# Will this change to a Trainium2 kernel pass its check?

The kernel runs 3 model parts in a row (gpt2xl, stablelm, starcoder3) on the 8 cores of one Trainium2 chip. It is written with Tile and Bass and kept as a source tree under src/, which a build step joins into one file. The check builds it, runs it in the instruction-level simulator with the race detector on, and compares the outputs with a reference. The source before the change passes.

## The change

~~~diff
--- a/src/common/exchange.py
+++ b/src/common/exchange.py
@@ -26,7 +26,7 @@
                               dma_engine_mask=peer.peer_dma_mask)
             else:
                 cc.wait_entry_barrier(synchronizes=[out])
-                cc.wait_inc(sem, sum(p.peer_dma_mask.bit_count() for p in peers), acquire=[out])
+                cc.wait_inc(sem, sum(p.peer_dma_mask.bit_count() for p in peers), acquire=[out[1:8]])
         m.nc.sync.dma_start(out[0], src)
 def opened(m, outs, sems):
     return m.tc.collective(replica_groups=CHIP, sems=sems, shared_outs=outs)
--- a/src/gpt2xl/exchanges.py
+++ b/src/gpt2xl/exchanges.py
@@ -5,7 +5,7 @@
         hi = lo + 16 * (blocks[1] - blocks[0])
         x.scatter(m.mixown[lo:hi, :, :], m.mix[half][:, blocks[0]:blocks[1], :], "R (S a) i f -> S (i a) R f")
 def gather_h2(m, x):
-    for dst, src in zip(m.h2T, (m.h2own[:, 0, 0:c.CUT], m.h2own[:, 0, c.CUT:], m.h2own[:, 1])):
+    for dst, src in zip(m.h2T, (m.h2own[:, 1, 0:c.CUT], m.h2own[:, 1, c.CUT:], m.h2own[:, 0])):
         x.gather(dst.rearrange("p r k t -> p r (k t)"), src.rearrange("p k t -> p (k t)"), "R p f -> S p R f")
 def scatter_part(m, x, b):
     x.scatter(m.recv[b], m.part[b % 2], "R (S a) n -> S (R a) n")
--- a/src/gpt2xl/plan.py
+++ b/src/gpt2xl/plan.py
@@ -3,9 +3,9 @@
 def place(m):
     p = m.arena.place
     m.hT = [p(f"hT{h}", "D", h * 9984, [128, c.KT, c.HALF]) for h in range(2)]
-    tiles = ((0, c.CUT), (5376, c.KT - c.CUT), (9984, c.KT))
+    tiles = ((9984, c.CUT), (15360, c.KT - c.CUT), (0, c.KT))
     m.h2T = [p(f"h2T{i}", "D", at, [128, 8, n, 48]) for i, (at, n) in enumerate(tiles)]
-    m.recv = [p(f"recv{b}", "D", b * 3200, [128, c.D]) for b in range(c.BLOCKS)]
+    m.recv = [p(f"recv{b}", "D", at, [128, c.D]) for b, at in enumerate((9984, 13184, 0, 3200, 6400, 9600))]
     m.wqk = [p(f"wqk{i}", "E", 3328 * i, [128, c.KT, 128]) for i in range(3)]
     m.wv = p("wv", "E", 9984, [128, c.KT, 192])
     m.w24 = p("w24", "E", 14976, [128, c.KT, 192])
--- a/src/gpt2xl/up.py
+++ b/src/gpt2xl/up.py
@@ -2,7 +2,7 @@
 from src.gpt2xl import config as c
 ACT = mybir.ActivationFunctionType
 def tokens(m, half, k):
-    if half:
+    if not half:
         return m.h2T[2][:, :, k, :]
     return m.h2T[0][:, :, k, :] if k < c.CUT else m.h2T[1][:, :, k - c.CUT, :]
 def leave(m, s, half, f, bank, read):
@@ -13,12 +13,12 @@
     mark = m.act.tick(m.nc.scalar.activation(dst, src, ACT.Gelu_apprx_tanh, bias=m.cols1[:, 56 + f:57 + f]))
     bank.freed = (mark,)
     s.last(m.act, bank.f32, hid, m.cols1)
-def run(m, s, half, banks, after_first=None):
-    for group in ((0, 1, 2, 3), (4, 5, 6)) if not half else [(f,) for f in range(c.FT)]:
+def run(m, s, half, banks, groups, after_first=None):
+    for group in groups:
         marks = {}
         for ks in (range(c.CUT), range(c.CUT, c.KT)):
             for f in group:
-                bank = banks[(c.FT * half + f) % len(banks)]
+                bank = banks[f % len(banks)]
                 w = m.wup[:, :, 128 * f:128 * f + 128] if f < 6 else m.wup6
                 if not ks[0]:
                     m.pe.wait(*bank.freed)
@@ -26,10 +26,10 @@
                     inst = m.nc.tensor.matmul(bank.f32[:, 0:c.HALF], w[:, k, :], tokens(m, half, k), start=k == 0, stop=k == c.KT - 1)
                 marks[f] = m.pe.tick(inst)
                 s.last(m.pe, bank.f32, m.wup if f < 6 else m.wup6)
-            s.last(m.pe, *(m.h2T[2:] if half else m.h2T[0:1 + (ks[0] > 0)]))
+            s.last(m.pe, *(m.h2T[0:1 + (ks[0] > 0)] if half else m.h2T[2:]))
             if after_first and ks[0]:
                 after_first(marks[group[0]])
                 after_first = None
         for f in group:
-            leave(m, s, half, f, banks[(c.FT * half + f) % len(banks)], marks[f])
+            leave(m, s, half, f, banks[f % len(banks)], marks[f])
 
--- a/src/schedule.py
+++ b/src/schedule.py
@@ -59,11 +59,9 @@
     def loads_of_the_next(mark):
         weights(m, s, [(m.wd2, "stablelm_w_down")], mark)
         hidden2.up_weights(m, s)
-        keys3.load(m, s, m.V3, "v_past")
-    with section(m, "up0") as s:
-        up.run(m, s, 0, m.bank[0:4], loads_of_the_next)
+        down2.load_selectors(m, s)
     with section(m, "up1") as s:
-        up.run(m, s, 1, m.bank[0:4])
+        up.run(m, s, 1, m.bank[0:4], ((0, 1, 2, 3), (4, 5, 6)), loads_of_the_next)
 def block(m, x, b, banks, before=None):
     with section(m, f"down{b}") as s:
         if before:
@@ -72,81 +70,90 @@
     exchanges.scatter_part(m, x, b)
 def gpt2xl_down(m, x):
     low, high = m.bank[0:4], m.bank[4:8]
-    block(m, x, 0, high, lambda s: project3.load(m, s))
-    block(m, x, 1, low, lambda s: down2.load_selectors(m, s))
-    block(m, x, 2, high)
-    centred = {}
-    def sums(s):
+    block(m, x, 0, high)
+    block(m, x, 1, low)
+    with section(m, "up0") as s:
+        up.run(m, s, 0, high, [(f,) for f in range(4)])
         mark = finish.run(m, s, (0, 1), low, c2.STATS, enter2.statistics(m, s))
-        centred[0] = enter2.centre(m, s, mark)
-    block(m, x, 3, low, sums)
-    with section(m, "turn2") as s:
-        enter2.turn(m, s, centred[0], m.bank[0])
+        centred = enter2.centre(m, s, mark)
+        up.run(m, s, 0, high, [(f,) for f in range(4, 7)])
+        enter2.turn(m, s, centred, low[0])
     enter2.gather(m, x)
     exchanges.send_y0(m, x)
-    block(m, x, 4, high, lambda s: project3.key_value_weights(m, s))
-    block(m, x, 5, low)
 def ahead(m, x):
+    low, high = m.bank[0:4], m.bank[4:8]
+    block(m, x, 5, high)
+    block(m, x, 2, low, lambda s: project3.load(m, s))
     with section(m, "ahead") as s:
+        ready = ahead2.hidden(m, s, m.bank[4:7])
+        first = ahead2.down(m, s, 0, (m.bank[7], m.bank[0]), ready)
+        second = ahead2.down(m, s, 1, m.bank[1:3], ready)
+        first(s)
+    enter3.gather_parts(m, x, 0)
+    with section(m, "ahead_b") as s:
+        second(s)
+    enter3.gather_parts(m, x, 1)
+    block(m, x, 3, high, lambda s: enter3.selectors(m, s))
+    block(m, x, 4, low)
+    m.todo.add(hidden2.units(m, m.bank[5:8]) + down2.units(m, (m.bank[7], m.bank[5], m.bank[6])))
+def starcoder3_enter(m, x):
+    with section(m, "rows3") as s:
+        mark = enter3.sums(m, s, m.bank[4])
         weights(m, s, [(m.wo3, "starcoder3_w_o")])
+        m.todo.fill(s)
+        mark = enter3.spread(m, s, mark, m.bank[0])
+        m.todo.fill(s)
+        mark = enter3.centre(m, s, mark, m.bank[0])
+        h3 = enter3.turn(m, s, mark, m.bank[1])
         wide = lambda name: m.ins["starcoder3_" + name][None, :].partition_broadcast(24)
         m.stream.load(s, m.b3w, [(m.b3w[:, a:a + n], wide(name)) for a, name, n in ((0, "b_q", 384), (384, "b_k", 32), (416, "b_v", 32))])
-        ready = ahead2.hidden(m, s, m.bank[4:7])
-        ahead2.down(m, s, 0, (m.bank[7], m.bank[0]), ready)
-    enter3.gather_parts(m, x, 0)
-    with section(m, "ahead_b") as s:
-        ahead2.down(m, s, 1, m.bank[1:3], ready)
-    enter3.gather_parts(m, x, 1)
-    m.todo.add(hidden2.units(m, m.bank[5:8]) + down2.units(m, (m.bank[7], m.bank[5], m.bank[6])))
+        project3.run(m, s, h3, m.bank[2])
+def starcoder3_wait(m, x):
+    project3.scatter(m, x)
+    down2.scatter_a(m, x)
     with section(m, "finish_b") as s:
+        m.todo.fill(s, 2)
+        finish.run(m, s, (2, 3, 4, 5), m.bank[0:4], c1.CHUNKS)
         m.todo.fill(s, 3)
-        finish.run(m, s, (2, 3, 4, 5), m.bank[0:4], c1.CHUNKS)
-        enter3.selectors(m, s)
-        m.todo.fill(s, 4)
-def starcoder3_enter(m, x):
-    down2.scatter_a(m, x)
     exchanges.gather_rest(m, x)
-    with section(m, "rows3") as s:
-        mark = enter3.sums(m, s, m.bank[4])
-        enter3.own_columns(m, s, mark)
+    exchanges.store_y0(m)
+    with section(m, "own3") as s:
+        enter3.own_columns(m, s)
         m.stream.load(s, m.bo3w, [(m.bo3w, m.ins["starcoder3_b_o"][None, :].partition_broadcast(24))])
-        m.todo.fill(s)
-        mark = enter3.centre(m, s, enter3.spread(m, s, mark, m.bank[0]), m.bank[0])
-        m.todo.fill(s)
-        project3.run(m, s, enter3.turn(m, s, mark, m.bank[1]), m.bank[2])
-    project3.scatter(m, x)
-    exchanges.store_y0(m)
-    with section(m, "wait3") as s:
-        m.todo.fill(s, 6)
-        m.todo.flush(s)
-    assert not m.todo.units
-    for n in range(2):
-        down2.scatter_b(m, x, n)
+        m.todo.fill(s, 3)
 def starcoder3_attend(m, x):
     past, new = m.bank[1:3], m.bank[3]
     with section(m, "scores3") as s:
+        turned = rotary3.key(m, s)
+        views, marks = scores3.past_scores(m, s, rotary3.query(m, s, m.bank[0]), past)
+        m.todo.fill(s)
+        new_mark = scores3.new_scores(m, s, rotary3.key_columns(m, s, m.bank[4], turned), new)
+        m.todo.flush(s)
         m.act.tick(m.nc.scalar.activation(m.warm, m.minus_half, mybir.ActivationFunctionType.Exp))
         s.last(m.act, m.warm, m.minus_half)
-        turned = rotary3.key(m, s)
-        views, marks = scores3.past_scores(m, s, rotary3.query(m, s, m.bank[0]), past)
-        new_mark = scores3.new_scores(m, s, rotary3.key_columns(m, s, m.bank[4], turned), new)
-        m.sp.wait(new_mark)
+        keys3.load(m, s, m.V3, "v_past", new_mark)
     exchanges.store_rest(m)
     with section(m, "values3") as s:
         mark = scores3.minus_max(m, s, views, marks, new_mark, new, past, m.bank[0])
+        m.todo.fill(s)
         marks = scores3.exponentials(m, s, views, mark, new, past)
-        values3.run(m, s, marks, m.bank[4], m.bank[5])
+        m.todo.fill(s, 3)
+        values3.run(m, s, marks, m.bank[4], m.bank[0])
+        m.todo.flush(s)
     values3.gather(m, x)
-    with section(m, "finish2") as s:
-        down2.finish(m, s, m.bank[0])
+    for n in range(2):
+        down2.scatter_b(m, x, n)
+    with section(m, "warm3") as s:
         warm.keep(m, s, m.bank[7], 8)
-    down2.send(m, x)
 def starcoder3_leave(m, x):
     with section(m, "output3") as s:
         output3.run(m, s, m.bank[6])
     output3.gather(m, x)
+    with section(m, "finish2") as s:
+        down2.finish(m, s, m.bank[0])
+    down2.send(m, x)
+    output3.store(m)
     down2.store(m)
-    output3.store(m)
 def phase(m, sems, outs, *stages):
     with exchange.opened(m, outs, sems) as cc:
         x = exchange.Phase(m, cc)
@@ -163,6 +170,7 @@
     phase(m, 5, [m.mixown, m.K24, m.V24], gpt2xl_attention)
     phase(m, 3, m.h2T, gpt2xl_middle)
     gpt2xl_up(m)
-    phase(m, 13, [*m.recv, m.h1T, m.y0all, m.p16, m.p8], gpt2xl_down, ahead)
-    phase(m, 12, [m.recvA, m.recvB, m.q72, m.kn, m.vn, m.mixall, m.y0rest, m.y1a, m.y1b, m.y2], starcoder3_enter, starcoder3_attend, starcoder3_leave)
+    phase(m, 5, [*m.recv[0:2], m.h1T, m.y0all], gpt2xl_down)
+    phase(m, 8, [*m.recv[2:6], m.p16, m.p8], ahead, starcoder3_enter)
+    phase(m, 12, [m.recvA, m.recvB, m.q72, m.kn, m.vn, m.mixall, m.y0rest, m.y1a, m.y1b, m.y2], starcoder3_wait, starcoder3_attend, starcoder3_leave)
 
--- a/src/stablelm/ahead.py
+++ b/src/stablelm/ahead.py
@@ -34,6 +34,8 @@
     chains = [[(m.hidA[0:c.frows(f), f, :], m.wd2[0:c.frows(f), f, a:a + 512], 0) for f in range(c.FT)] + residual(m, slice(0, 64), a)
               for a in (1024 * n, 1024 * n + 512)]
     outs, mark = gemm.beside(m, s, c.NA, 512, banks, chains, ready[0], later={3: ready[1]})
-    for g, line in enumerate((m.dve, m.act)):
-        flip.copied(m, s, line, m.partA[n][:, 512 * g:512 * g + 512], outs[g], mark, banks[g])
+    def follow(s):
+        for g, line in enumerate((m.dve, m.act)):
+            flip.copied(m, s, line, m.partA[n][:, 512 * g:512 * g + 512], outs[g], mark, banks[g])
+    return follow
 
--- a/src/stablelm/enter.py
+++ b/src/stablelm/enter.py
@@ -27,7 +27,7 @@
     m.dve.wait(mark)
     for j in range(2):
         part = ps.rearrange("p (k j a) -> p j k a", k=16, j=2)[:, j]
-        tmp = m.gained[:, j, :].rearrange("p (k a) -> p k a", k=16)
+        tmp = m.gained.rearrange("p (k a) -> p k a", k=16)
         mark = m.dve.tick(nc.vector.tensor_tensor(tmp, part, gain, ALU.mult))
         m.dve.wait(mark)
         mark = m.dve.tick(nc.vector.tensor_tensor(m.h1own[j], tmp, bias, ALU.add))
--- a/src/stablelm/plan.py
+++ b/src/stablelm/plan.py
@@ -7,14 +7,14 @@
     m.wgu = p("wgu", "C", 40960, [128, c.KT, 128])
     m.wd2 = p("wd2", "A", 0, [128, c.FT, c.D])
     m.sel = p("sel", "G", 14976, [96, c.NA + c.NB])
-    m.xhatl = p("xhatl", "D", 2048, [96, c.D])
-    m.gained = p("gained", "D", 0, [128, 2, 256], F32)
+    m.xhatl = p("xhatl", "E", 8192, [96, c.D])
+    m.gained = p("gained", "E", 12288, [128, 256], F32)
     m.h1own = [p(f"h1own{j}", "G", 13952 + 512 * j, [128, c.KT, 16]) for j in range(2)]
-    m.h1T = p("h1T", "F", 11136, [128, 16, 256])
-    m.siluA = p("siluA", "F", 3072, [128, c.FT, c.NA], F32)
+    m.h1T = p("h1T", "E", 0, [128, 16, 256])
+    m.siluA = p("siluA", "F", 11136, [128, c.FT, c.NA], F32)
     m.hidA = p("hidA", "B", 41504, [128, c.FT, c.NA])
     m.partA = [p(f"partA{n}", "F", 2048 * n, [64, c.D // 2]) for n in range(2)]
-    m.recvA = p("recvA", "F", 4736, [64, c.D])
+    m.recvA = p("recvA", "F", 12672, [64, c.D])
     m.hid2 = p("hid2", "G", 0, [128, c.FT, c.NB])
     m.silu = [p(f"silu{i}", "G", 1536 + 512 * i, [128, c.NB], F32) for i in range(2)]
     m.part2 = [p(f"part2{n}", "B", 2048 * n, [128, 1024]) for n in range(2)]
--- a/src/starcoder3/enter.py
+++ b/src/starcoder3/enter.py
@@ -7,10 +7,10 @@
     x.gather(m.p16[:, 1024 * n:1024 * n + 1024], m.partA[n][1:33:2, :], "R p n -> S (R p) n")
     x.gather(m.p8[64 * n:64 * n + 64, :], m.partA[n][33:49:2, :], "R p n -> S (R p) n")
 def selectors(m, s):
-    src = m.ident.rearrange("p (g t) -> p g t", g=4).unsqueeze(2).to_broadcast([128, 4, 4, 32])
-    mark = m.dve.tick(m.nc.vector.tensor_copy(m.spread.rearrange("p g (h t) -> p g h t", h=4), src))
-    s.last(m.dve, m.spread, m.ident)
-    return mark
+    for n, to in enumerate(m.spread):
+        src = m.ident[:, 64 * n:64 * n + 64].rearrange("p (g t) -> p g t", g=2).unsqueeze(2).to_broadcast([128, 2, 4, 32])
+        m.dve.tick(m.nc.vector.tensor_copy(to.rearrange("p g (h t) -> p g h t", h=4), src))
+    s.last(m.dve, *m.spread, m.ident)
 def sums(m, s, bank):
     m.pe.wait(*bank.freed)
     for g in range(4):
@@ -37,9 +37,9 @@
     at = 0
     for g, n in enumerate((2, 2, 1, 1)):
         out, src = bank.f32[:, at:at + 6 * n].rearrange("p (i n) -> p i n", n=6), m.st3.unsqueeze(1).to_broadcast([128, n, 6])
-        inst, at = m.nc.tensor.matmul(out, m.spread[:, g, :], src, start=not g, stop=False, skip_group_check=True), at + 6 * n
+        inst, at = m.nc.tensor.matmul(out, m.spread[g // 2][:, g % 2, :], src, start=not g, stop=False, skip_group_check=True), at + 6 * n
     mark = m.pe.tick(inst)
-    s.last(m.pe, m.spread, m.st3, bank.f32)
+    s.last(m.pe, *m.spread, m.st3, bank.f32)
     return mark
 def centre(m, s, mark, bank):
     m.dve.wait(mark)
@@ -48,8 +48,8 @@
     s.last(m.dve, m.mv3, bank.f32)
     root, _ = norm.scales(m, s, m.mv3, c.EPS, mark, bias=False)
     return norm.centred(m, s, m.dve, m.xhat3, m.x3, m.mv3, root)
-def own_columns(m, s, ready):
-    whole = m.stream.load(s, m.x3w, [(m.x3w[:, 512 * g:512 * g + 512], m.x3[c.tokens(g % 4), :]) for g in range(6)], ready, reads=(m.x3,))
+def own_columns(m, s):
+    whole = m.stream.load(s, m.x3w, [(m.x3w[:, 512 * g:512 * g + 512], m.x3[c.tokens(g % 4), :]) for g in range(6)], reads=(m.x3,))
     m.stream.load(s, m.x3own, [(m.x3own, m.x3w[:, bass.ds(m.pid * 384, 384)])], whole, reads=(m.x3w,))
 def turn(m, s, ready, bank):
     nc = m.nc
--- a/src/starcoder3/plan.py
+++ b/src/starcoder3/plan.py
@@ -6,10 +6,10 @@
     m.Kn = p("Kn", "E", 0, [128, c.PAIRS, c.NJ, 128])
     m.V3 = p("V3", "E", 0, [128, c.PAIRS, c.NJ, 128])
     m.w3 = p("w3", "B", 0, [128, c.KT, 448])
-    m.w3s = p("w3s", "F", 0, [128, 2, c.KT, 32])
+    m.w3s = p("w3s", "E", 13312, [128, 2, c.KT, 32])
     m.b3w = p("b3w", "B", 42272, [24, 448])
-    m.p16 = p("p16", "D", 0, [128, c.DIN])
-    m.p8 = p("p8", "D", 4096, [128, c.DIN // 2])
+    m.p16 = p("p16", "D", 12800, [128, c.DIN])
+    m.p8 = p("p8", "D", 16896, [128, c.DIN // 2])
     m.wo3 = p("wo3", "B", 21504, [128, c.KT, 384])
     m.gb3 = p("gb3", "K", 1408, [128, 12, 4])
     m.stage3 = p("stage3", "H", 1024, [12, 512])
@@ -19,41 +19,41 @@
 def enter(m, p):
     m.x3w = m.nc.dram_tensor("x3w", [c.T, c.D], BF16)[:, :]
     m.arena.whole[m.x3w.tensor.name] = m.x3w
+    m.x3 = p("x3", "D", 12800, [128, 512])
+    m.xhat3 = p("xhat3", "D", 13824, [128, 512])
+    m.gained3 = p("gained3", "D", 14848, [128, c.KT, 24], F32)
+    m.h3T = p("h3T", "D", 17152, [128, c.KT, 24])
+    m.spread = [p("spread0", "G", 13952, [128, 2, 128], F32), p("spread1", "D", 18944, [128, 2, 128], F32)]
+    m.st3 = p("st3", "K", 1952, [128, 6], F32)
+    m.mv3 = p("mv3", "K", 2272, [128, 4], F32)
+    m.q3 = p("q3", "B", 0, [24, 448], F32)
+    m.q3low = p("q3low", "B", 1792, [24, 448], F32)
+def attention(m, p):
+    m.q72 = p("q72", "F", 16768, [72, 128], F32)
+    m.kn = p("kn", "F", 17280, [3, 256], F32)
+    m.vn = p("vn", "F", 18304, [3, 256], F32)
+    m.mixall = p("mixall", "B", 39936, [128, 8, 72])
+    m.y2 = p("y2", "E", 0, [24, 8, 384])
+    m.y3low = p("y3low", "H", 3712, [24, 384], F32)
     m.y3 = p("y3", "D", 0, [24, 384])
     m.x3own = p("x3own", "D", 1024, [24, 384])
-    m.gained3 = p("gained3", "D", 4096, [128, c.KT, 24], F32)
-    m.x3 = p("x3", "D", 16640, [128, 512])
-    m.xhat3 = p("xhat3", "D", 17664, [128, 512])
-    m.spread = p("spread", "D", 10496, [128, 4, 128], F32)
-    m.st3 = p("st3", "K", 1952, [128, 6], F32)
-    m.mv3 = p("mv3", "K", 2272, [128, 4], F32)
-    m.h3T = p("h3T", "B", 39936, [128, c.KT, 24])
-    m.q3 = p("q3", "D", 8192, [24, 448], F32)
-    m.q3low = p("q3low", "H", 3712, [24, 448], F32)
-def attention(m, p):
-    m.y2 = p("y2", "E", 0, [24, 8, 384])
-    m.y3low = p("y3low", "H", 3712, [24, 384], F32)
-    m.mixc = p("mixc", "D", 18432, [128, 24, 24])
-    m.q72 = p("q72", "H", 0, [72, 128], F32)
-    m.kn = p("kn", "H", 512, [3, 256], F32)
-    m.vn = p("vn", "H", 1536, [3, 256], F32)
-    m.mixall = p("mixall", "H", 2560, [128, 8, 72])
-    m.vnb = p("vnb", "D", 12544, [3, 256])
-    m.turn = [p(f"turn{i}", "D", 13056 + 512 * i, [72, 128], F32) for i in range(2)]
+    m.turn = [p(f"turn{i}", "D", 6912 + 512 * i, [72, 128], F32) for i in range(2)]
     m.turn += [p(f"turn{i}", "D", i * 1024, [3, 256], F32) for i in (2, 3)]
-    m.qr = p("qr", "D", 14080, [72, 128])
-    m.kr = p("kr", "D", 14336, [3, 256])
-    m.qT3 = p("qT3", "D", 14848, [128, 72])
-    m.kT3 = p("kT3", "D", 15008, [128, 2, 3])
-    m.mx3 = [p(f"mx3{i}", "D", 15040 + 160 * i, [128, 72]) for i in range(3)]
-    m.snb = p("snb", "D", 15520, [3, 72])
-    m.diag = p("diag", "D", 15680, [72, 72])
-    m.neg72 = p("neg72", "D", 15840, [72, 1], F32)
-    m.bo3w = p("bo3w", "D", 15872, [24, 384])
-    m.P3 = p("P3", "D", 6400, [128, c.NJ, c.NS])
-    m.pnew = p("pnew", "D", 8000, [3, 72])
-    m.mixT3 = p("mixT3", "D", 9984, [128, 72])
-    m.rs = p("rs", "D", 10144, [128, 72], F32)
+    m.P3 = p("P3", "D", 4096, [128, c.NJ, c.NS])
+    m.pnew = p("pnew", "D", 5696, [3, 72])
+    m.mixT3 = p("mixT3", "D", 5856, [128, 72])
+    m.rs = p("rs", "D", 6016, [128, 72], F32)
+    m.vnb = p("vnb", "D", 6400, [3, 256])
+    m.qr = p("qr", "D", 7936, [72, 128])
+    m.kr = p("kr", "D", 9984, [3, 256])
+    m.qT3 = p("qT3", "D", 10496, [128, 72])
+    m.kT3 = p("kT3", "D", 10656, [128, 2, 3])
+    m.mx3 = [p(f"mx3{i}", "D", 10688 + 160 * i, [128, 72]) for i in range(3)]
+    m.snb = p("snb", "D", 11168, [3, 72])
+    m.diag = p("diag", "D", 11328, [72, 72])
+    m.neg72 = p("neg72", "D", 11488, [72, 1], F32)
+    m.bo3w = p("bo3w", "D", 11520, [24, 384])
+    m.mixc = p("mixc", "D", 14848, [128, 24, 24])
     m.cosb = p("cosb", "K", 3040, [72, 64])
     m.sinb = p("sinb", "K", 3168, [72, 64])
     m.ss = p("ss", "K", 3296, [72, 2, 64], F32)
--- a/src/starcoder3/project.py
+++ b/src/starcoder3/project.py
@@ -2,11 +2,12 @@
 from src.starcoder3 import config as c
 def load(m, s):
     short = [m.ins["starcoder3_" + n].rearrange("(g p j) n -> p g (j n)", g=6, j=4) for n in ("w_k", "w_v")]
-    m.stream.load(s, m.w3s, [(m.w3s[:, i].rearrange("p (g j) n -> p g (j n)", j=4), w) for i, w in enumerate(short)])
+    ready = m.stream.load(s, m.w3s, [(m.w3s[:, i].rearrange("p (g j) n -> p g (j n)", j=4), w) for i, w in enumerate(short)])
     w_q = m.ins["starcoder3_w_q"].rearrange("(g p j) n -> p g j n", g=6, j=4)
     m.stream.load(s, m.w3, [(m.w3[:, 4 * g:4 * g + 4, 0:384], w_q[:, g]) for g in range(6)])
-def key_value_weights(m, s):
-    m.pool.settle()
+    key_value_weights(m, s, ready)
+def key_value_weights(m, s, ready):
+    m.pool.wait(ready)
     for i in range(2):
         m.pool.tick(m.nc.gpsimd.tensor_copy(m.w3[:, :, 384 + 32 * i:416 + 32 * i], m.w3s[:, i]))
     s.last(m.pool, m.w3, m.w3s)
~~~

## Review

Nothing has been printed yet beyond the change itself, which moves many tiles, splits one phase in two and narrows one acquire to out[1:8]. What do the first 80 lines of src/schedule.py run before the changed down stage?

~~~text
$ cat -n src/schedule.py | sed -n '1,80p'
1	from concourse import mybir
2	from src.common import consts, exchange, warm
3	from src.common.lines import section
4	from src.common.stream import tiled
5	from src.gpt2xl import attention, down, exchanges, finish, front, head24, loads, norm2, pads, project, up, vectors
6	from src.gpt2xl import config as c1
7	from src.stablelm import ahead as ahead2
8	from src.stablelm import config as c2
9	from src.stablelm import down as down2
10	from src.stablelm import enter as enter2
11	from src.stablelm import hidden as hidden2
12	from src.starcoder3 import constants as constants3
13	from src.starcoder3 import enter as enter3
14	from src.starcoder3 import keys as keys3
15	from src.starcoder3 import output as output3
16	from src.starcoder3 import project as project3
17	from src.starcoder3 import rotary as rotary3
18	from src.starcoder3 import scores as scores3
19	from src.starcoder3 import values as values3
20	def weights(m, s, names, *after):
21	    for dst, name in names:
22	        m.stream.load(s, dst, tiled(dst, m.ins[name]), *after)
23	def prologue(m):
24	    front.start(m)
25	    vectors.first(m)
26	    consts.make(m)
27	    scratch = m.mixT.rearrange("p k t -> p (k t)")
28	    consts.pick(m, scratch[:, 0:128].rearrange("p (r a) -> p r a", r=8))
29	    constants3.pick8(m, scratch[:, 128:192].rearrange("p (r a) -> p r a", r=8))
30	    constants3.make(m)
31	    pads.first(m)
32	def gpt2xl_attention(m, x):
33	    head24.gather(m, x)
34	    state = ({}, {}, {})
35	    attention.run_a(m, state)
36	    exchanges.scatter_mix(m, x, 0)
37	    attention.run_b(m, state)
38	    exchanges.scatter_mix(m, x, 1)
39	    with section(m, "own") as s:
40	        project.residual(m, s)
41	        constants3.signed_sine(m, s)
42	    with section(m, "b_down") as s:
43	        loads.bias_down(m, s)
44	    with section(m, "head24") as s:
45	        head24.attend(m, s, m.bank[0:5])
46	def gpt2xl_middle(m, x):
47	    with section(m, "project") as s:
48	        mixT = project.turned(m, s, m.bank[0:2])
49	        keys3.load(m, s, m.Kn, "k_past", m.pe.mark())
50	        hidden2.gate_weights(m, s)
51	        pads.repeated(m, s)
52	        mark = project.multiply(m, s, mixT, m.bank[2:6])
53	        norm2.run(m, s, mark, m.bank[6:8] + m.bank[0:2])
54	    exchanges.gather_h2(m, x)
55	    with section(m, "keys") as s:
56	        norm2.with_bias(m, s)
57	        keys3.turn(m, s, m.bank[2:6])
58	def gpt2xl_up(m):
59	    def loads_of_the_next(mark):
60	        weights(m, s, [(m.wd2, "stablelm_w_down")], mark)
61	        hidden2.up_weights(m, s)
62	        keys3.load(m, s, m.V3, "v_past")
63	    with section(m, "up0") as s:
64	        up.run(m, s, 0, m.bank[0:4], loads_of_the_next)
65	    with section(m, "up1") as s:
66	        up.run(m, s, 1, m.bank[0:4])
67	def block(m, x, b, banks, before=None):
68	    with section(m, f"down{b}") as s:
69	        if before:
70	            before(s)
71	        down.run(m, s, b, banks)
72	    exchanges.scatter_part(m, x, b)
73	def gpt2xl_down(m, x):
74	    low, high = m.bank[0:4], m.bank[4:8]
75	    block(m, x, 0, high, lambda s: project3.load(m, s))
76	    block(m, x, 1, low, lambda s: down2.load_selectors(m, s))
77	    block(m, x, 2, high)
78	    centred = {}
79	    def sums(s):
80	        mark = finish.run(m, s, (0, 1), low, c2.STATS, enter2.statistics(m, s))
~~~

Lines 1 to 66 of src/schedule.py show the up sections around keys3.load of V3. What do the remaining stages and their phases do?

~~~text
$ cat -n src/schedule.py | sed -n '80,159p'
80	        mark = finish.run(m, s, (0, 1), low, c2.STATS, enter2.statistics(m, s))
81	        centred[0] = enter2.centre(m, s, mark)
82	    block(m, x, 3, low, sums)
83	    with section(m, "turn2") as s:
84	        enter2.turn(m, s, centred[0], m.bank[0])
85	    enter2.gather(m, x)
86	    exchanges.send_y0(m, x)
87	    block(m, x, 4, high, lambda s: project3.key_value_weights(m, s))
88	    block(m, x, 5, low)
89	def ahead(m, x):
90	    with section(m, "ahead") as s:
91	        weights(m, s, [(m.wo3, "starcoder3_w_o")])
92	        wide = lambda name: m.ins["starcoder3_" + name][None, :].partition_broadcast(24)
93	        m.stream.load(s, m.b3w, [(m.b3w[:, a:a + n], wide(name)) for a, name, n in ((0, "b_q", 384), (384, "b_k", 32), (416, "b_v", 32))])
94	        ready = ahead2.hidden(m, s, m.bank[4:7])
95	        ahead2.down(m, s, 0, (m.bank[7], m.bank[0]), ready)
96	    enter3.gather_parts(m, x, 0)
97	    with section(m, "ahead_b") as s:
98	        ahead2.down(m, s, 1, m.bank[1:3], ready)
99	    enter3.gather_parts(m, x, 1)
100	    m.todo.add(hidden2.units(m, m.bank[5:8]) + down2.units(m, (m.bank[7], m.bank[5], m.bank[6])))
101	    with section(m, "finish_b") as s:
102	        m.todo.fill(s, 3)
103	        finish.run(m, s, (2, 3, 4, 5), m.bank[0:4], c1.CHUNKS)
104	        enter3.selectors(m, s)
105	        m.todo.fill(s, 4)
106	def starcoder3_enter(m, x):
107	    down2.scatter_a(m, x)
108	    exchanges.gather_rest(m, x)
109	    with section(m, "rows3") as s:
110	        mark = enter3.sums(m, s, m.bank[4])
111	        enter3.own_columns(m, s, mark)
112	        m.stream.load(s, m.bo3w, [(m.bo3w, m.ins["starcoder3_b_o"][None, :].partition_broadcast(24))])
113	        m.todo.fill(s)
114	        mark = enter3.centre(m, s, enter3.spread(m, s, mark, m.bank[0]), m.bank[0])
115	        m.todo.fill(s)
116	        project3.run(m, s, enter3.turn(m, s, mark, m.bank[1]), m.bank[2])
117	    project3.scatter(m, x)
118	    exchanges.store_y0(m)
119	    with section(m, "wait3") as s:
120	        m.todo.fill(s, 6)
121	        m.todo.flush(s)
122	    assert not m.todo.units
123	    for n in range(2):
124	        down2.scatter_b(m, x, n)
125	def starcoder3_attend(m, x):
126	    past, new = m.bank[1:3], m.bank[3]
127	    with section(m, "scores3") as s:
128	        m.act.tick(m.nc.scalar.activation(m.warm, m.minus_half, mybir.ActivationFunctionType.Exp))
129	        s.last(m.act, m.warm, m.minus_half)
130	        turned = rotary3.key(m, s)
131	        views, marks = scores3.past_scores(m, s, rotary3.query(m, s, m.bank[0]), past)
132	        new_mark = scores3.new_scores(m, s, rotary3.key_columns(m, s, m.bank[4], turned), new)
133	        m.sp.wait(new_mark)
134	    exchanges.store_rest(m)
135	    with section(m, "values3") as s:
136	        mark = scores3.minus_max(m, s, views, marks, new_mark, new, past, m.bank[0])
137	        marks = scores3.exponentials(m, s, views, mark, new, past)
138	        values3.run(m, s, marks, m.bank[4], m.bank[5])
139	    values3.gather(m, x)
140	    with section(m, "finish2") as s:
141	        down2.finish(m, s, m.bank[0])
142	        warm.keep(m, s, m.bank[7], 8)
143	    down2.send(m, x)
144	def starcoder3_leave(m, x):
145	    with section(m, "output3") as s:
146	        output3.run(m, s, m.bank[6])
147	    output3.gather(m, x)
148	    down2.store(m)
149	    output3.store(m)
150	def phase(m, sems, outs, *stages):
151	    with exchange.opened(m, outs, sems) as cc:
152	        x = exchange.Phase(m, cc)
153	        for stage in stages:
154	            stage(m, x)
155	        assert x.used == sems, x.used
156	def run(m):
157	    prologue(m)
158	    front.run(m)
159	    with section(m, "vectors") as s:
~~~

The closing stages of the present order are printed above. How does src/common/lines.py define section, tick, wait and last, and what does a section leave ordered at its end?

~~~text
$ cat -n src/common/lines.py | sed -n '1,48p'
1	from contextlib import contextmanager
2	class Line:
3	    def __init__(self, m, name, engine, step=1):
4	        self.name, self.e, self.sem, self.step = name, engine, m.tc.alloc_semaphore("line_" + name), step
5	        self.n, self.seen, self.part = 0, {}, None
6	    def tick(self, inst):
7	        inst.then_inc(self.sem, self.step)
8	        self.n += self.step
9	        return self, self.n, self.part
10	    def wait(self, *marks):
11	        for mark in marks:
12	            if mark is None or mark[2] != self.part or self.seen.get(mark[0].name, 0) >= mark[1]:
13	                continue
14	            self.seen[mark[0].name] = mark[1]
15	            self.e.wait_ge(mark[0].sem, mark[1])
16	    def mark(self):
17	        return self, self.n, self.part
18	    def settle(self):
19	        self.wait(self.mark())
20	class Section:
21	    def __init__(self, m, serial):
22	        self.m, self.ends, self.serial = m, {}, serial
23	    def last(self, line, *tensors):
24	        for t in tensors:
25	            name = t.tensor.name
26	            self.ends.setdefault(name, [self.m.arena.whole[name], {}])[1][line.name] = (line, line.n)
27	    def fill(self, done):
28	        for t, by in self.ends.values():
29	            for line, n in by.values():
30	                done.setdefault((line.sem, n), []).append(t)
31	        for line in self.m.lines:
32	            if line.n:
33	                done.setdefault((line.sem, line.n), [])
34	@contextmanager
35	def section(m, name):
36	    done, s = {}, Section(m, m.sections)
37	    m.sections += 1
38	    for line in m.lines:
39	        line.n, line.seen, line.part = 0, {}, s.serial
40	    with m.tc.tile_critical(name=name, done=done):
41	        yield s
42	        s.fill(done)
43	def make(m):
44	    nc = m.nc
45	    m.sections = 0
46	    m.pe, m.act, m.dve, m.pool, m.sp = (
47	        Line(m, n, e) for n, e in (("pe", nc.tensor), ("act", nc.scalar), ("dve", nc.vector), ("pool", nc.gpsimd), ("sp", nc.sync)))
48	    m.lines = [m.pe, m.act, m.dve, m.pool, m.sp]
~~~

The change passes waits to stream.load and drops others. How does src/common/stream.py issue loads, which queue does it use, and what orders a load after older readers of the same bytes?

~~~text
$ cat -n src/common/stream.py | sed -n '1,21p'
1	from src.common.lines import Line
2	RING = 8
3	class Stream:
4	    def __init__(self, m):
5	        self.m, self.n = m, 0
6	        self.slots = [Line(m, f"load{i}", None, step=16) for i in range(RING)]
7	        m.lines += self.slots
8	    def load(self, s, dst, parts, *after, reads=(), by=None):
9	        slot, line = self.slots[self.n % RING], by or self.m.sp
10	        self.n += 1
11	        if slot.n:
12	            line.wait(slot.mark())
13	        line.wait(*after)
14	        for to, src in parts:
15	            mark = slot.tick(line.e.dma_start(to, src))
16	        s.last(slot, dst, *reads)
17	        return mark
18	def tiled(dst, src):
19	    n, rest = divmod(src.shape[0], 128)
20	    parts = [(dst[:, 0:n, :], src[0:n * 128, :].rearrange("(k p) n -> p k n", p=128))]
21	    return parts + ([(dst[0:rest, n, :], src[n * 128:, :])] if rest else [])
~~~

Sections order waits within themselves and report ends by s.last; lines.py line 40 hands them to tile_critical as a done map. What do the docs pages say of tile_critical, its done map and overlapping fixed addresses?

~~~text
$ grep -rnE 'tile_critical|done=|alloc_sbuf_tensor_at|acquire=|shared_outs|entry barrier' docs
(library or docs, not printed)
~~~

The docs grep pointed to docs/trainium-docs/programming-models/02-tile.md lines 118 to 160 for sections and aliases. What orders a section with done= after earlier accesses to aliased bytes, and within its own body?

~~~text
$ cat -n docs/trainium-docs/programming-models/02-tile.md | sed -n '116,166p'
(library or docs, not printed)
~~~

x3, xhat3, gained3 and h3T lie over p16 and p8 in D, and own_columns lost its mark. Which waits in src/starcoder3/enter.py order sums, x3 writes and readers inside rows3?

~~~text
$ cat -n src/starcoder3/enter.py | sed -n '1,72p'
1	from concourse import bass, mybir
2	from src.common import norm
3	from src.common.consts import rows_of
4	from src.starcoder3 import config as c
5	ALU = mybir.AluOpType
6	def gather_parts(m, x, n):
7	    x.gather(m.p16[:, 1024 * n:1024 * n + 1024], m.partA[n][1:33:2, :], "R p n -> S (R p) n")
8	    x.gather(m.p8[64 * n:64 * n + 64, :], m.partA[n][33:49:2, :], "R p n -> S (R p) n")
9	def selectors(m, s):
10	    src = m.ident.rearrange("p (g t) -> p g t", g=4).unsqueeze(2).to_broadcast([128, 4, 4, 32])
11	    mark = m.dve.tick(m.nc.vector.tensor_copy(m.spread.rearrange("p g (h t) -> p g h t", h=4), src))
12	    s.last(m.dve, m.spread, m.ident)
13	    return mark
14	def sums(m, s, bank):
15	    m.pe.wait(*bank.freed)
16	    for g in range(4):
17	        m.nc.tensor.matmul(bank.f32[c.quadrant(g), :], rows_of(m, 0, 32), m.p16[:, 512 * g:512 * g + 512], start=True, stop=False,
18	                           tile_position=(0, 32 * g))
19	    for g in range(4):
20	        half, a = slice(g // 2 * 64, g // 2 * 64 + 64), g % 2 * 512
21	        inst = m.nc.tensor.matmul(bank.f32[c.quadrant(g), :], m.pick8[half, 0:32], m.p8[half, a:a + 512], start=False, stop=True,
22	                                  tile_position=(g // 2 * 64, 32 * g))
23	    mark = m.pe.tick(inst)
24	    s.last(m.pe, m.p16, m.p8, m.pick, m.pick8, bank.f32)
25	    m.act.wait(mark)
26	    a = m.act.tick(m.nc.scalar.copy(m.x3[64:128, :], bank.f32[64:128, :]))
27	    m.dve.wait(mark)
28	    d = m.dve.tick(m.nc.vector.tensor_copy(m.x3[0:64, :], bank.f32[0:64, :]))
29	    bank.freed = (a, d)
30	    m.dve.wait(a, d)
31	    mark = m.dve.tick(m.nc.vector.bn_stats(m.st3, m.x3))
32	    s.last(m.act, m.x3, bank.f32)
33	    s.last(m.dve, m.x3, m.st3, bank.f32)
34	    return mark
35	def spread(m, s, mark, bank):
36	    m.pe.wait(mark, *bank.freed)
37	    at = 0
38	    for g, n in enumerate((2, 2, 1, 1)):
39	        out, src = bank.f32[:, at:at + 6 * n].rearrange("p (i n) -> p i n", n=6), m.st3.unsqueeze(1).to_broadcast([128, n, 6])
40	        inst, at = m.nc.tensor.matmul(out, m.spread[:, g, :], src, start=not g, stop=False, skip_group_check=True), at + 6 * n
41	    mark = m.pe.tick(inst)
42	    s.last(m.pe, m.spread, m.st3, bank.f32)
43	    return mark
44	def centre(m, s, mark, bank):
45	    m.dve.wait(mark)
46	    mark = m.dve.tick(m.nc.vector.bn_aggr(m.mv3[:, 0:2], bank.f32[:, 0:36].rearrange("p (i n) -> p i n", n=6)))
47	    bank.freed = (mark,)
48	    s.last(m.dve, m.mv3, bank.f32)
49	    root, _ = norm.scales(m, s, m.mv3, c.EPS, mark, bias=False)
50	    return norm.centred(m, s, m.dve, m.xhat3, m.x3, m.mv3, root)
51	def own_columns(m, s, ready):
52	    whole = m.stream.load(s, m.x3w, [(m.x3w[:, 512 * g:512 * g + 512], m.x3[c.tokens(g % 4), :]) for g in range(6)], ready, reads=(m.x3,))
53	    m.stream.load(s, m.x3own, [(m.x3own, m.x3w[:, bass.ds(m.pid * 384, 384)])], whole, reads=(m.x3w,))
54	def turn(m, s, ready, bank):
55	    nc = m.nc
56	    xhat = m.xhat3.rearrange("t (p j) -> t j p", j=4)
57	    m.pe.wait(ready, *bank.freed)
58	    for j in range(4):
59	        inst = nc.tensor.transpose(bank.bf16[:, 128 * j:128 * j + 128], xhat[:, j, :], m.ident)
60	    m.dve.wait(m.pe.tick(inst))
61	    s.last(m.pe, m.xhat3, m.ident, bank.f32)
62	    ps = bank.bf16[:, 0:512].rearrange("p (j g t) -> p g j t", j=4, g=4)
63	    marks = []
64	    for g in (0, 2, 4):
65	        gain, bias = (m.gb3[:, v + g:v + g + 2, :].unsqueeze(3).to_broadcast([128, 2, 4, c.T]) for v in (0, 6))
66	        wide = lambda t: t[:, 4 * g:4 * g + 8, :].rearrange("p (g j) t -> p g j t", j=4)
67	        mark = m.dve.tick(nc.vector.tensor_tensor(wide(m.gained3), ps[:, g % 4:g % 4 + 2, :, 0:c.T], gain, ALU.mult))
68	        m.dve.wait(mark)
69	        marks.append(m.dve.tick(nc.vector.tensor_tensor(wide(m.h3T), wide(m.gained3), bias, ALU.add)))
70	    bank.freed = (mark,)
71	    s.last(m.dve, bank.f32, m.gained3, m.h3T, m.gb3)
72	    return marks
~~~

The change puts q3 at B 0 and q3low at B 1792, inside w3 at B 0. Does src/starcoder3/project.py write them while its own matmuls may still read w3?

~~~text
$ cat -n src/starcoder3/project.py | sed -n '1,20p'
1	from src.common import gemm
2	from src.starcoder3 import config as c
3	def load(m, s):
4	    short = [m.ins["starcoder3_" + n].rearrange("(g p j) n -> p g (j n)", g=6, j=4) for n in ("w_k", "w_v")]
5	    m.stream.load(s, m.w3s, [(m.w3s[:, i].rearrange("p (g j) n -> p g (j n)", j=4), w) for i, w in enumerate(short)])
6	    w_q = m.ins["starcoder3_w_q"].rearrange("(g p j) n -> p g j n", g=6, j=4)
7	    m.stream.load(s, m.w3, [(m.w3[:, 4 * g:4 * g + 4, 0:384], w_q[:, g]) for g in range(6)])
8	def key_value_weights(m, s):
9	    m.pool.settle()
10	    for i in range(2):
11	        m.pool.tick(m.nc.gpsimd.tensor_copy(m.w3[:, :, 384 + 32 * i:416 + 32 * i], m.w3s[:, i]))
12	    s.last(m.pool, m.w3, m.w3s)
13	def run(m, s, ready, bank):
14	    pairs = [(m.ident[0:24, 0:24], m.b3w)] + [(m.h3T[:, k, :], m.w3[:, k, :]) for k in range(c.KT)]
15	    (low, high), mark = gemm.twins(m, s, 24, 448, bank, pairs, ready[0], later={9: ready[1], 17: ready[2]})
16	    gemm.summed(m, s, m.q3, low, high, m.q3low, mark, bank)
17	def scatter(m, x):
18	    x.scatter(m.q72, m.q3[:, 0:384].rearrange("t (h e) -> t h e", h=3), "R (S t) h e -> S (R t h) e")
19	    x.scatter(m.kn, m.q3[:, 384:416], "R (S t) n -> S t (R n)")
20	    x.scatter(m.vn, m.q3[:, 416:448], "R (S t) n -> S t (R n)")
~~~

project.py lines 15 and 16 leave the matmuls and the write of q3 to gemm.twins and gemm.summed. How does src/common/gemm.py wait for banks, later marks and partial sums?

~~~text
$ cat -n src/common/gemm.py | sed -n '1,48p'
1	from concourse import mybir
2	def chain(m, s, out, bank, pairs, *ready, later=None):
3	    m.pe.wait(*ready, *bank.freed)
4	    n = len(pairs)
5	    for k, (lhsT, rhs, *at) in enumerate(pairs):
6	        m.pe.wait(*(later or {}).get(k, ()))
7	        to = out[:, at[0]:at[0] + rhs.shape[-1]] if at else out
8	        inst = m.nc.tensor.matmul(to, lhsT, rhs, start=k == 0, stop=k == n - 1)
9	    mark = m.pe.tick(inst)
10	    _listed(m, s, [bank], pairs)
11	    return mark
12	def _listed(m, s, banks, pairs):
13	    seen = set()
14	    for t in (*(bank.f32 for bank in banks), *(t for pair in pairs for t in pair[:2])):
15	        if t.tensor.name not in seen:
16	            seen.add(t.tensor.name)
17	            s.last(m.pe, t)
18	def twins(m, s, rows, cols, bank, pairs, *ready, later=None):
19	    parts = [bank.f32[a:a + rows, 0:cols] for a in (0, 64)]
20	    m.pe.wait(*ready, *bank.freed)
21	    n = len(pairs)
22	    for k, (lhsT, rhs) in enumerate(pairs):
23	        m.pe.wait((later or {}).get(k))
24	        inst = m.nc.tensor.matmul(parts[k % 2], lhsT, rhs, start=k < 2, stop=k >= n - 2, tile_position=(0, 64 * (k % 2)))
25	    mark = m.pe.tick(inst)
26	    _listed(m, s, [bank], pairs)
27	    return parts, mark
28	def beside(m, s, rows, cols, banks, chains, *ready, later=None):
29	    outs = [bank.f32[a:a + rows, 0:cols] for bank, a in zip(banks, (0, 64))]
30	    m.pe.wait(*ready, *banks[0].freed, *banks[1].freed)
31	    for k in range(max(map(len, chains))):
32	        m.pe.wait((later or {}).get(k))
33	        for g in range(2):
34	            for lhsT, rhs, *at in chains[g][k:k + 1]:
35	                a = at[0] if at else 0
36	                inst = m.nc.tensor.matmul(outs[g][:, a:a + rhs.shape[-1]], lhsT, rhs, start=k == 0, stop=k == len(chains[g]) - 1,
37	                                          tile_position=(lhsT.start_partition(), 64 * g))
38	    mark = m.pe.tick(inst)
39	    _listed(m, s, banks, [*chains[0], *chains[1]])
40	    return outs, mark
41	def summed(m, s, out, low, high, tmp, mark, bank):
42	    m.act.wait(mark)
43	    a = m.act.tick(m.nc.scalar.copy(tmp, low))
44	    m.dve.wait(a)
45	    d = m.dve.tick(m.nc.vector.tensor_tensor(out, tmp, high, mybir.AluOpType.add))
46	    bank.freed = (a, d)
47	    s.last(m.act, tmp, bank.f32)
48	    s.last(m.dve, out, tmp, bank.f32)
~~~

The block order becomes 0, 1, up0, 5, 2, 3, 4 with hid1 written first. Which half of hid does each block read in src/gpt2xl/down.py?

~~~text
$ grep -rnE 'hid|def place|return|half|h2own|= [0-9(]|part\[' src/gpt2xl/down.py
4:    nc, at, hid, hid6 = m.nc, 128 * (c.place(b) % 3), m.hid[c.place(b) // 3], m.hid6[c.place(b) // 3]
8:            nc.tensor.matmul(banks[n].f32[:, 0:size], hid[:, f, at:at + 128], m.wdn[:, f, a:a + size], start=f == 0, stop=False)
12:        marks.append(m.pe.tick(nc.tensor.matmul(banks[n].f32[:, 0:size], hid6[rows, at:at + 128], m.wdn6[rows, :], start=False, stop=True,
15:    s.last(m.pe, hid, hid6, m.wdn, m.wdn6)
17:        flip.copied(m, s, (m.dve, m.act)[n % 2], m.part[b % 2][:, a:a + size], banks[n].f32[:, 0:size], marks[n], banks[n])
~~~

gemm.twins waits on ready and bank.freed alone at line 20, and by the rules for section bodies Tile puts no wait between two instructions of one body. The change loads b3w in rows3 right before project3.run reads it. Which lines of src name b3w, or wait on a mark of its load?

~~~text
$ grep -rnE 'b3w|"b3w"|42272|h3T' src
src/starcoder3/project.py:14:    pairs = [(m.ident[0:24, 0:24], m.b3w)] + [(m.h3T[:, k, :], m.w3[:, k, :]) for k in range(c.KT)]
src/starcoder3/plan.py:10:    m.b3w = p("b3w", "B", 42272, [24, 448])
src/starcoder3/plan.py:30:    m.h3T = p("h3T", "B", 39936, [128, c.KT, 24])
src/starcoder3/enter.py:69:        marks.append(m.dve.tick(nc.vector.tensor_tensor(wide(m.h3T), wide(m.gained3), bias, ALU.add)))
src/starcoder3/enter.py:71:    s.last(m.dve, bank.f32, m.gained3, m.h3T, m.gb3)
src/schedule.py:93:        m.stream.load(s, m.b3w, [(m.b3w[:, a:a + n], wide(name)) for a, name, n in ((0, "b_q", 384), (384, "b_k", 32), (416, "b_v", 32))])
~~~

down.py line 4 picks the half of hid by place(b)//3, and blocks 0, 1, 5 run around up0. Does place in src/gpt2xl/config.py put 0 and 1 in half 1, so that hid1 is enough for the first two blocks?

~~~text
$ cat -n src/gpt2xl/config.py | sed -n '1,17p'
1	T, D, HD, SLOTS = 768, 1600, 64, 3
2	BLOCKS, HALF = 6, 384
3	KT = 13
4	OWN = 16
5	EPS = 1e-5
6	FF = 800
7	FT = 7
8	CHUNKS = [(n * 400, 400) for n in range(4)]
9	OCHUNKS = [(0, 448), (448, 448), (896, 448), (1344, 256)]
10	ROWS = 96
11	CUT = 7
12	def place(b):
13	    return (b - 2) % 6
14	def krows(k):
15	    return min(128, D - 128 * k)
16	def frows(f):
17	    return min(128, FF - 128 * f)
~~~

config.py lines 12 to 13 put blocks 5, 0 and 1 in half 1, which closes the hid order. The b3w grep printed one load at schedule.py line 93 and one read at project.py line 14. Does the check report that pair?

## Verdict

1. The change moves the b3w load from section "ahead" (schedule.py line 93) into section "rows3", directly before project3.run. Before, load and reader stood in different sections, and Tile ordered them at the edges from the s.last entry in stream.py line 16.
2. Now both are in one body, and Tile puts no wait between two instructions of one body. The mark returned by stream.load is dropped. project.py line 14 makes b3w an operand of the first matmul; gemm.twins line 20 waits for ready[0], a DVE mark of h3T, and bank.freed. The later marks are DVE marks too. No PE wait names the load's semaphore, so the DMA write and the PE read at B 42272 are unordered, even if the bytes likely arrive in time.
3. Closed: w3s, because Pool waits for ready. x3 over p16 (mark of sums, enter.py lines 23 to 28). q3 over w3 (gemm.py line 42). Block order: place puts 0, 1 and 5 in half 1.
4. The unordered b3w pair weighs most and the race detector likely reports it.

Forecast: data race.

## The check

~~~text
tile_stack_gpt2xl_stablelm_starcoder3.py: 46 modules, 1811 lines
E   concourse.bass_interp.WorkerRaceCondition: Worker process crashed during simulation: 1 (exit code 1), 2 (exit code 1), 3 (exit code 1), 4 (exit code 1), 5 (exit code 1), 6 (exit code 1), 7 (exit code 1), 8 (exit code 1)
E   Worker 1 raised bass_rust.RaceCondition: Single-core race (core 0)
E   WRITE(timed_kernel/gained_198) without proper synchronization with prior op READ(timed_kernel/gained_198) which is DVE instruction #200, but this WRITE is only synchronized with DVE instructions through #199.
E   Prior Instruction I-2240 : DVE TensorTensor wait:S[line_dve]>=157 out=[dt.bfloat16@timed_kernel/h1own0_199_set:[[256, 128], [1, 256]]] in=[dt.float32@timed_kernel/gained_198_set:[[256, 128], [1, 256]], dt.float32@timed_kernel/cols2_99_set+16:[[32, 128], [1, 16], [0, 16]]] op=AluOpType.add  update:S[line_dve]++1 layer=timed_kernel
E   Current Instruction I-2241 : DVE TensorTensor out=[dt.float32@timed_kernel/gained_198_set:[[256, 128], [1, 256]]] in=[dt.bfloat16@bank0_set+16:[[1024, 128], [32, 16], [1, 16]], dt.float32@timed_kernel/cols2_99_set:[[32, 128], [1, 16], [0, 16]]] op=AluOpType.mult  update:S[line_dve]++1 layer=timed_kernel
E   Prior READ AP: PhysicalAccessPattern(ap=[[256, 128], [1, 256]], offset=0, dtype=dt.float32, dynamic_ap_info=None, memref='timed_kernel/gained_198', memsetref='timed_kernel/gained_198_set', shape_register=None, bass_ap=None)
E   Current WRITE AP: PhysicalAccessPattern(ap=[[256, 128], [1, 256]], offset=0, dtype=dt.float32, dynamic_ap_info=None, memref='timed_kernel/gained_198', memsetref='timed_kernel/gained_198_set', shape_register=None, bass_ap=None)
E   Shadow view of prior READ:1437
E   Shadow view of current WRITE:1437
E   Prior Instruction Traceback:
E     File "test_sim_stack_gpt2xl_stablelm_starcoder3.py", line 1161, in test_tile_stack_gpt2xl_stablelm_starcoder3
E       _rtest()
E     File "test_sim_stack_gpt2xl_stablelm_starcoder3.py", line 867, in test_tile_stack_gpt2xl_stablelm_starcoder3
E       _ret = tile_stack_gpt2xl_stablelm_starcoder3_kernel(tc, ins, outs)
E     File "src/main.py:30, in tile_stack_gpt2xl_stablelm_starcoder3_kernel
E       schedule__run(m)
E     File "src/schedule.py:173, in schedule__run
E       schedule__phase(m, 5, [*m.recv[0:2], m.h1T, m.y0all], schedule__gpt2xl_down)
E     File "src/schedule.py:161, in schedule__phase
E       stage(m, x)
E     File "src/schedule.py:80, in schedule__gpt2xl_down
E       stablelm_enter__turn(m, s, centred, low[0])
E     File "src/stablelm/enter.py:33, in stablelm_enter__turn
E       mark = m.dve.tick(nc.vector.tensor_tensor(m.h1own[j], tmp, bias, stablelm_enter__ALU.add))
E   Current Instruction Traceback:
E     File "test_sim_stack_gpt2xl_stablelm_starcoder3.py", line 1161, in test_tile_stack_gpt2xl_stablelm_starcoder3
E       _rtest()
E     File "test_sim_stack_gpt2xl_stablelm_starcoder3.py", line 867, in test_tile_stack_gpt2xl_stablelm_starcoder3
E       _ret = tile_stack_gpt2xl_stablelm_starcoder3_kernel(tc, ins, outs)
E     File "src/main.py:30, in tile_stack_gpt2xl_stablelm_starcoder3_kernel
E       schedule__run(m)
E     File "src/schedule.py:173, in schedule__run
E       schedule__phase(m, 5, [*m.recv[0:2], m.h1T, m.y0all], schedule__gpt2xl_down)
E     File "src/schedule.py:161, in schedule__phase
E       stage(m, x)
E     File "src/schedule.py:80, in schedule__gpt2xl_down
E       stablelm_enter__turn(m, s, centred, low[0])
E     File "src/stablelm/enter.py:31, in stablelm_enter__turn
E       mark = m.dve.tick(nc.vector.tensor_tensor(tmp, part, gain, stablelm_enter__ALU.mult))
E   caused by RuntimeError: in instruction I-2241: OpDebugInfo(OpDebugInfoData { op_name: None, tensorizer_id: None, filename: Some("tile_stack_gpt2xl_stablelm_starcoder3.py"), lineno: Some(1068), bass_funcname: Some("stablelm_enter__turn"), kernel_name: Some("test_tile_stack_gpt2xl_stablelm_starcoder3:timed_kernel"), 
E   (The other workers' errors are in this exception's `raised`, and on stderr.)
1 failed
~~~

## Finding the cause

The check did not report the b3w pair; it stopped earlier, on gained. Both instructions are in src/stablelm/enter.py, lines 33 and 31, on DVE. Does a DVE wait on the mark of line 33 end this report, and does the b3w pair come up after it?

The race detector names a DVE write of gained at src/stablelm/enter.py line 31 against the earlier DVE read of gained at line 33. The change in src/stablelm/plan.py shrinks gained from [128, 2, 256] to [128, 256], and enter.py line 30 drops the index j, so both rounds of the loop use the same bytes. Line 32 waits for the multiply before the addition reads gained, but nothing waits for the addition of round 0 before the multiply of round 1 writes gained again. The message gives the counts: the read is DVE instruction #200, while the write is synchronized only through #199. Tile puts no wait between two instructions of one section body, and for this pair the order on DVE alone did not satisfy the detector.

~~~diff
--- a/src/stablelm/enter.py
+++ b/src/stablelm/enter.py
@@ -31,6 +31,7 @@
         mark = m.dve.tick(nc.vector.tensor_tensor(tmp, part, gain, ALU.mult))
         m.dve.wait(mark)
         mark = m.dve.tick(nc.vector.tensor_tensor(m.h1own[j], tmp, bias, ALU.add))
+        m.dve.wait(mark)
         s.last(m.dve, m.h1own[j])
     bank.freed = (mark,)
     s.last(m.dve, m.gained, m.cols2, bank.f32)
~~~

The report on gained should be gone, since the second multiply then follows the mark of the first addition. The run likely stops later in rows3 with a race between the DMA write of b3w and the PE read in project3.run, because that pair still has no wait.

~~~text
tile_stack_gpt2xl_stablelm_starcoder3.py: 46 modules, 1812 lines
E   concourse.bass_interp.WorkerRaceCondition: Worker process crashed during simulation: 1 (exit code 1), 2 (exit code 1), 3 (exit code 1), 4 (exit code 1), 5 (exit code 1), 6 (exit code 1), 7 (exit code 1), 8 (exit code 1)
E   Worker 1 raised bass_rust.RaceCondition: Single-core race (core 0)
E   READ(timed_kernel/b3w_221) without proper synchronization with prior op WRITE(timed_kernel/b3w_221) that updates line_load7 to 96, but this READ only waited on line_load7 >= 80. The prior op is SDMA packets on HWDGE queue of SP (qSPDynamicHW) engines 0,1,2,3,4,5,6,7,8,9,10,11 (#82 on engine 0).
E   Prior Instruction I-3095 :  SP DMACopy wait:S[line_load7]>=80 out=[dt.bfloat16@timed_kernel/b3w_221_set:[[448, 24], [1, 384]]] in=[dt.bfloat16@starcoder3_b_q_set:[[0, 24], [1, 384]]] queue=qSPDynamicHW mode=Copy oob_is_err=True cce_op=AluOpType.bypass single_packet=False ant_dge_precooked=True  update:S[line_load7]+=16 layer=timed_kernel
E   Current Instruction I-3099 :  PE Matmult wait:S[line_dve]>=174 out=[dt.float32@bank2_set:[[512, 24], [1, 448]]] in=[dt.bfloat16@timed_kernel/b3w_221_set:[[448, 24], [1, 448]], dt.bfloat16@timed_kernel/ident_94_set:[[128, 24], [1, 24]]] start_tensor_calc=True stop_tensor_calc=False tile_size=(32, 32) tile_position=(0, 0)  layer=timed_kernel
E   Prior WRITE AP: PhysicalAccessPattern(ap=[[448, 24], [1, 384]], offset=0, dtype=dt.bfloat16, dynamic_ap_info=None, memref='timed_kernel/b3w_221', memsetref='timed_kernel/b3w_221_set', shape_register=None, bass_ap=None)
E   Current READ AP: PhysicalAccessPattern(ap=[[448, 24], [1, 448]], offset=0, dtype=dt.bfloat16, dynamic_ap_info=None, memref='timed_kernel/b3w_221', memsetref='timed_kernel/b3w_221_set', shape_register=None, bass_ap=None)
E   Shadow view of prior WRITE:1801
E   Shadow view of current READ:1894
E   Prior Instruction Traceback:
E     File "test_sim_stack_gpt2xl_stablelm_starcoder3.py", line 1161, in test_tile_stack_gpt2xl_stablelm_starcoder3
E       _rtest()
E     File "test_sim_stack_gpt2xl_stablelm_starcoder3.py", line 867, in test_tile_stack_gpt2xl_stablelm_starcoder3
E       _ret = tile_stack_gpt2xl_stablelm_starcoder3_kernel(tc, ins, outs)
E     File "src/main.py:30, in tile_stack_gpt2xl_stablelm_starcoder3_kernel
E       schedule__run(m)
E     File "src/schedule.py:174, in schedule__run
E       schedule__phase(m, 8, [*m.recv[2:6], m.p16, m.p8], schedule__ahead, schedule__starcoder3_enter)
E     File "src/schedule.py:161, in schedule__phase
E       stage(m, x)
E     File "src/schedule.py:109, in schedule__starcoder3_enter
E       m.stream.load(s, m.b3w, [(m.b3w[:, a:a + n], wide(name)) for a, name, n in ((0, "b_q", 384), (384, "b_k", 32), (416, "b_v", 32))])
E     File "src/common/stream.py:15, in load
E       mark = slot.tick(line.e.dma_start(to, src))
E   Current Instruction Traceback:
E     File "test_sim_stack_gpt2xl_stablelm_starcoder3.py", line 1161, in test_tile_stack_gpt2xl_stablelm_starcoder3
E       _rtest()
E     File "test_sim_stack_gpt2xl_stablelm_starcoder3.py", line 867, in test_tile_stack_gpt2xl_stablelm_starcoder3
E       _ret = tile_stack_gpt2xl_stablelm_starcoder3_kernel(tc, ins, outs)
E     File "src/main.py:30, in tile_stack_gpt2xl_stablelm_starcoder3_kernel
E       schedule__run(m)
E     File "src/schedule.py:174, in schedule__run
E       schedule__phase(m, 8, [*m.recv[2:6], m.p16, m.p8], schedule__ahead, schedule__starcoder3_enter)
E     File "src/schedule.py:161, in schedule__phase
E       stage(m, x)
E     File "src/schedule.py:110, in schedule__starcoder3_enter
E       starcoder3_project__run(m, s, h3, m.bank[2])
E     File "src/starcoder3/project.py:16, in starcoder3_project__run
E       (low, high), mark = common_gemm__twins(m, s, 24, 448, bank, pairs, ready[0], later={9: ready[1], 17: ready[2]})
E     File "src/common/gemm.py:24, in common_gemm__twins
E       inst = m.nc.tensor.matmul(parts[k % 2], lhsT, rhs, start=k < 2, stop=k >= n - 2, tile_position=(0, 64 * (k % 2)))
E   caused by RuntimeError: in instruction I-3099: OpDebugInfo(OpDebugInfoData { op_name: None, tensorizer_id: None, filename: Some("tile_stack_gpt2xl_stablelm_starcoder3.py"), lineno: Some(431), bass_funcname: Some("common_gemm__twins"), kernel_name: Some("test_tile_stack_gpt2xl_stablelm_starcoder3:timed_kernel"), 
E   (The other workers' errors are in this exception's `raised`, and on stderr.)
1 failed
~~~

The report on gained is gone, and the check stopped on b3w: the DMA of schedule.py line 109 raises line_load7 to 96, while the PE read at gemm.py line 24 waited only for 80. stream.load returns the mark of its last part. Does a PE wait on that mark before project3.run end the race?

The race detector names a PE read of b3w in gemm.twins line 24, called from src/schedule.py line 110, against the SP DMA write from line 109: the write raises line_load7 to 96, and the read has waited only for 80. The change moved this load from section "ahead" into section "rows3", directly ahead of project3.run. Across sections, Tile made the reader wait through the s.last entry of src/common/stream.py line 16. Between two instructions of one body Tile puts no wait, and the mark that stream.load returns is dropped. gemm.twins waits on ready[0], a DVE mark, and on bank.freed, so nothing orders PE after the three DMAs of the load. Waiting for the mark of the last part covers all three.

~~~diff
--- a/src/schedule.py
+++ b/src/schedule.py
@@ -106,7 +106,7 @@
         mark = enter3.centre(m, s, mark, m.bank[0])
         h3 = enter3.turn(m, s, mark, m.bank[1])
         wide = lambda name: m.ins["starcoder3_" + name][None, :].partition_broadcast(24)
-        m.stream.load(s, m.b3w, [(m.b3w[:, a:a + n], wide(name)) for a, name, n in ((0, "b_q", 384), (384, "b_k", 32), (416, "b_v", 32))])
+        m.pe.wait(m.stream.load(s, m.b3w, [(m.b3w[:, a:a + n], wide(name)) for a, name, n in ((0, "b_q", 384), (384, "b_k", 32), (416, "b_v", 32))]))
         project3.run(m, s, h3, m.bank[2])
 def starcoder3_wait(m, x):
     project3.scatter(m, x)
~~~

The race on b3w should be gone, since PE then follows all three DMAs of the load before its first matmul of project3.run. The check likely passes; the least examined part left is the last phase, with the backlog units inside scores3 and values3.

~~~text
tile_stack_gpt2xl_stablelm_starcoder3.py: 46 modules, 1812 lines
Relative error of output 0 in the simulator: 3.959e-03
Relative error of output 1 in the simulator: 5.808e-03
Relative error of output 2 in the simulator: 6.412e-03
1 passed
~~~

The fix was run again with one part left out at a time (lines of the changed kernel):
- src/schedule.py:109: needed; without it: E   concourse.bass_interp.WorkerRaceCondition: Worker process crashed during simulation: 1 (exit code 1), 2 (exit code 1), 3 (exit code 1), 4 (exit code 1), 5 (exit code 1), 6 (exit code 1), 7 (exit c
- src/stablelm/enter.py:34: needed; without it: E   concourse.bass_interp.WorkerRaceCondition: Worker process crashed during simulation: 1 (exit code 1), 2 (exit code 1), 3 (exit code 1), 4 (exit code 1), 5 (exit code 1), 6 (exit code 1), 7 (exit c

## Why

Two pairs, each inside one section body, were unordered. src/stablelm/plan.py shrinks gained to [128, 256], so in src/stablelm/enter.py the DVE multiply of round 1 (line 31) rewrites what the addition of round 0 (line 33) reads; the first run raised RaceCondition there. With a wait on the addition's mark, the next run raised it on b3w: the b_q DMA of its load takes line_load7 to 96, and the PE read had waited only for 80. With a PE wait on the load's mark too, the check passed; with either wait left out it failed.

The gained and b3w pairs failed on shared bytes in one body without a wait on the earlier access's mark; they held with that wait and, before the change, with separate halves of gained and with the b3w load and read in different sections.

Read before the verdict: src/schedule.py:1-80, src/schedule.py:80-159, src/common/lines.py:1-48, src/common/stream.py:1-21, docs/trainium-docs/programming-models/02-tile.md:116-166, src/starcoder3/enter.py:1-72, src/starcoder3/project.py:1-20, src/common/gemm.py:1-48, src/gpt2xl/config.py:1-17.
